# Will this change to a Trainium2 kernel pass its check?

The kernel runs 3 model parts in a row (gemma, jetmoe, whisper) on the 8 cores of one Trainium2 chip. It is written with Tile and Bass and kept as a source tree under src/, which a build step joins into one file. The check builds it, runs it in the instruction-level simulator with the race detector on, and compares the outputs with a reference. The source before the change passes.

## The change

~~~diff
--- a/src/common/exchange.py
+++ b/src/common/exchange.py
@@ -81,7 +81,7 @@
         self._sent()
         self.unread.append((lane, EVERY_PAIR, [src for _, src in every]))
         return Arrival(self, slot, EVERY_PAIR, [dst for dst, _ in every])
-    def root(self, place, src, landing, tracked=False, settle=False):
+    def root(self, place, src, landing, tracked=False):
         slot, lane, topology = self.arrivals.pop(0), None if tracked else self._lane(), self.net.topology
         self.unread_by_root += [] if tracked else [(lane, src)]
         for arm, rank in topology.arms(POOL):
@@ -93,9 +93,13 @@
             self.cc.remote_dma(
                 place(rank), src, remote_sem=slot, pid=root.pnc, routing_id=root.rid, dma_engine_mask=mask, **how
             )
-            for sent_on, source in self.unread_by_root if settle else ():
-                self.cc.wait_inc(sent_on, mask.bit_count(), acquire_for_writing=[source])
         self._sent()
+    def settle_root(self):
+        for arm, rank in self.net.topology.arms(POOL):
+            if rank:
+                count = self.net.topology.engines(arm, 0).bit_count()
+                for sent_on, source in self.unread_by_root:
+                    self.cc.wait_inc(sent_on, count, acquire_for_writing=[source])
     def _settle_oldest(self):
         lane, count, sources = self.unread.pop(0)
         self.cc.wait_inc(lane, count, acquire_for_writing=sources, block_collective=True)
--- a/src/jetmoe/combine.py
+++ b/src/jetmoe/combine.py
@@ -62,7 +62,7 @@
             return near[ts(rank % 2, OWN), rank // 2, :]
         return far[0][ts(rank - IN_SBUF[i], OWN), :]
     landing = [near[:], *(rows[:, :] for rows in far)]
-    k.ex.root(place, near[0:OWN, 0, :], landing, settle=i == len(BATCHES) - 1)
+    k.ex.root(place, near[0:OWN, 0, :], landing)
 def store(k, i):
     cols, n = batch_columns(i), IN_SBUF[i] * QOWN
     out = k.out[:, cols].rearrange("(b q) f -> b q f", b=TB)
--- a/src/jetmoe/order.py
+++ b/src/jetmoe/order.py
@@ -108,6 +108,8 @@
     sum_batch(k, LAST)
     collect(k, LAST)
 def end(k):
+    k.map.free("rows", "early", "arrive")
+def settle(k):
     k.ex.settle()
-    k.map.free("rows", "early", "send", "arrive")
+    k.ex.settle_root()
 
--- a/src/schedule.py
+++ b/src/schedule.py
@@ -10,7 +10,7 @@
 from src.jetmoe.loads import load_gates, load_ring, weight_pieces
 from src.jetmoe.order import (
     begin_start, collect_first, end, fall_back, first_part, fourth_part, gate_projection, gather, last_rows, last_sums,
-    last_tiles, load_counts, rows, second_part, shared_tile, third_part, turn_half, up_projection,
+    last_tiles, load_counts, rows, second_part, settle, shared_tile, third_part, turn_half, up_projection,
 )
 from src.jetmoe.plan import add_slots, place_gates, place_last_bank, place_ring
 from src.whisper.config import D as D_WHISPER
@@ -102,14 +102,17 @@
     collect_first(j)
     background(w)
 def whisper(j, w):
+    def expert_layer_end():
+        last_sums(j)
+        end(j)
+        place_late(w)
     place_small(w)
-    first_norm(w, lambda: last_sums(j))
-    end(j)
-    place_late(w)
-    self_attention(w)
+    first_norm(w)
+    self_attention(w, expert_layer_end)
     first_residual(w)
     store(j, 0)
     queries(w)
+    settle(j)
     store(j, 1)
     store(j, 2)
     cross_half(w)
--- a/src/whisper/order.py
+++ b/src/whisper/order.py
@@ -29,12 +29,12 @@
     k.bg = Background(k, kv_units(k), reads)
     k.late = late_loads(k)
     k.middle = middle_loads(k)
-def first_norm(k, meanwhile):
+def first_norm(k):
     ln1_normalize(k)
     k.bg.run("T00 T01")
     k.warm(3, 4)
     ln1_transpose(k)
-    meanwhile()
+    k.warm(5, 4)
     out = residual_columns(k)
     project_qkv(k, 0)
     project_qkv(k, 1)
@@ -42,14 +42,14 @@
     evacuate_qk(k)
     swap_c(k)
     project_qkv(k, 2)
-def self_attention(k):
+def self_attention(k, meanwhile):
     run = k.bg.run
     self_transposes(k)
     self_scores(k, 0)
     self_scores(k, 1)
     evacuate_v(k)
+    meanwhile()
     run("k_bias K00a K01a")
-    k.warm(2, 0)
     self_softmax(k, 0)
     self_softmax(k, 1)
     self_mix_transpose(k, (0, 1))
~~~

## Review

The diff moves last_sums and end of the expert layer and place_late of Whisper into self_attention, and the settling of the root sends after queries. What do the lines of the exchange class say about lanes and unread sends?

~~~text
$ cat -n src/common/exchange.py | sed -n '1,80p'
1	import concourse.bass as bass
2	from concourse.kernels.custom_comms import collective
3	from src.common.topology import Topology
4	from src.common.types import ALL, ALU, POOL, as_ap
5	RING = 42
6	EVERY_PAIR = 16
7	def _dims(n):
8	    return " ".join("abcd"[:n])
9	def slots(n):
10	    return dict(repeat=f"R p {_dims(n)} -> S p R {_dims(n)}")
11	def stacked(n):
12	    return dict(repeat=f"R p {_dims(n)} -> S (R p) {_dims(n)}")
13	def dealt(n):
14	    return dict(rearrange=f"R (S p) {_dims(n)} -> S (R p) {_dims(n)}")
15	class Arrival:
16	    def __init__(self, block, slot, count, landing):
17	        self.block, self.slot, self.count, self.landing = block, slot, count, landing
18	    def wait(self):
19	        self.block.cc.wait_inc(self.slot, self.count, acquire=self.landing)
20	class Exchange:
21	    STREAMS = 4
22	    def __init__(self, tc):
23	        self.tc, self.nc = tc, tc.nc
24	        self.topology = Topology(tc)
25	        self.opened = 0
26	    def open(self, outs, sends, lanes, ledger=False):
27	        block = Block(self, f"stream{self.opened % self.STREAMS}", outs, sends, lanes, ledger, first=not self.opened)
28	        self.opened += 1
29	        return block
30	    def sum_to_owners(self, parts, mine):
31	        collective(self.tc, "ReduceScatter", ALU.add, ALL, ins=[parts], outs=[mine])
32	class Block:
33	    def __init__(self, net, stream, outs, sends, lanes, ledger, first):
34	        self.net, self.nc, self.ledger = net, net.nc, ledger
35	        n = RING if first else sends + lanes
36	        self.block = net.tc.collective(
37	            replica_groups=ALL, shared_outs=[as_ap(o) for o in outs], sems=n, stream=stream
38	        )
39	        self.cc = self.block.__enter__()
40	        slots = list(self.cc.sems)[n - sends - lanes :]
41	        self.arrivals, self.lanes = slots[:sends], slots[sends:]
42	        self.unread = []
43	        self.unread_by_root = []
44	    @property
45	    def last_send(self):
46	        return self.cc.last_trigger
47	    def _sent(self):
48	        if self.block is not None:
49	            self.block.__exit__(None, None, None)
50	            self.block = None
51	    def _lane(self):
52	        if self.ledger:
53	            return self.lanes[0]
54	        lane = self.lanes.pop(0)
55	        self.lanes.append(lane)
56	        while any(u[0] is lane for u in self.unread):
57	            self._settle_oldest()
58	        return lane
59	    def everyone(self, dst, src, tracked=False, **pattern):
60	        slot, how = self.arrivals.pop(0), {}
61	        if not tracked:
62	            lane = how["local_sem"] = self._lane()
63	            self.unread.append((lane, self.nc.gpsimd.remote_dma_broadcast_local_sem_inc, [src]))
64	        count = self.cc.remote_dma_broadcast_einops(dst, src, remote_sem=slot, **how, **pattern)
65	        self._sent()
66	        return Arrival(self, slot, count, [dst])
67	    def both(self, piece):
68	        return self.swap(lambda parity: [(flip, [piece(parity)]) for flip in (1, 0)])
69	    def swap(self, moves):
70	        slot, lane, topology = self.arrivals.pop(0), self._lane(), self.net.topology
71	        for arm, rank in topology.arms(POOL):
72	            chosen, transfers = moves(rank % 2), []
73	            for n, (flip, pieces) in enumerate(chosen):
74	                peer = topology.peer(arm, rank ^ flip).pa
75	                to = [([src], [bass.Dst(dst, rid=peer.rid, pnc=peer.pnc, write_sem=slot.sem)]) for dst, src in pieces]
76	                mask = topology.share(arm, rank ^ flip, n, len(chosen))
77	                copy = dict(pieces=to, alu_op=bass.HOSTGEN_ALU_COPY)
78	                transfers.append(bass.RemoteDMATransfer(dma_engine_mask=mask, **copy))
79	            self.cc.remote_dma_fused(transfers, local_sem=lane)
80	        every = [piece for parity in range(2) for _, pieces in moves(parity) for piece in pieces]
~~~

Lines 52 to 58 of src/common/exchange.py show that a lane comes from a rotating list, or is the first one with ledger set. Hazards: the count met by the root waits, and the send memory, which end no longer frees. What do root, settle and _settle_oldest do with the shared lanes?

~~~text
$ cat -n src/common/exchange.py | sed -n '80,125p'
80	        every = [piece for parity in range(2) for _, pieces in moves(parity) for piece in pieces]
81	        self._sent()
82	        self.unread.append((lane, EVERY_PAIR, [src for _, src in every]))
83	        return Arrival(self, slot, EVERY_PAIR, [dst for dst, _ in every])
84	    def root(self, place, src, landing, tracked=False, settle=False):
85	        slot, lane, topology = self.arrivals.pop(0), None if tracked else self._lane(), self.net.topology
86	        self.unread_by_root += [] if tracked else [(lane, src)]
87	        for arm, rank in topology.arms(POOL):
88	            if not rank:
89	                self.cc.wait_inc(slot, topology.root_increments, acquire=landing)
90	                continue
91	            root, mask = topology.peer(arm, 0).pa, topology.engines(arm, 0)
92	            how = {} if tracked else {"local_sem": lane}
93	            self.cc.remote_dma(
94	                place(rank), src, remote_sem=slot, pid=root.pnc, routing_id=root.rid, dma_engine_mask=mask, **how
95	            )
96	            for sent_on, source in self.unread_by_root if settle else ():
97	                self.cc.wait_inc(sent_on, mask.bit_count(), acquire_for_writing=[source])
98	        self._sent()
99	    def _settle_oldest(self):
100	        lane, count, sources = self.unread.pop(0)
101	        self.cc.wait_inc(lane, count, acquire_for_writing=sources, block_collective=True)
102	    def release(self, tile):
103	        name = tile[:].tensor.name
104	        while any(src.tensor.name == name for u in self.unread for src in u[2]):
105	            self._settle_oldest()
106	    def settle(self):
107	        if self.ledger:
108	            total, sources = sum(u[1] for u in self.unread), [src for u in self.unread for src in u[2]]
109	            self.unread = [(self.lanes[0], total, sources)]
110	        while self.unread:
111	            self._settle_oldest()
~~~

Lines 84 to 98 show that the old root waits stood inside the last root call, on the ranks other than 0; lines 106 to 111 settle only the other sends. Which tiles are sent, and what do the lines of the combine file do in order?

~~~text
$ cat -n src/jetmoe/combine.py | sed -n '1,80p'
1	from src.common.exchange import dealt
2	from src.common.handover import store_on_root
3	from src.common.matmul import copy, product, turn_out
4	from src.common.types import ACT, ALU, BF16, DVE, F32, P, SP, ts
5	from src.jetmoe.config import BATCHES, CAP, E, GROUPS, IN_SBUF, OWN, QOWN, SUM_BANKS, TB, WIN, batch_columns, in_batch
6	def owned_mask(k):
7	    k.mask_own = k.map.tile("route", "mask_own", [OWN, E], BF16)
8	    k.nc.vector.tensor_scalar(k.mask_own[:], k.gates_own[:], 0.0, None, ALU.not_equal)
9	def owned_products(k):
10	    for i, (lhsT, rhs) in enumerate(((k.own_before[:], k.total[:]), (k.lower[0:OWN, 0:OWN], k.mask_own[:]))):
11	        product(k.nc, k.route_ps[0:OWN, 32 + i * E : 32 + (i + 1) * E], lhsT, rhs)
12	def owned_positions(k):
13	    k.own_pos = k.map.tile("route", "own_pos", [OWN, 2, E], F32)
14	    copy(k.nc, DVE, k.own_pos[:].rearrange("m a e -> m (a e)"), k.route_ps[0:OWN, 32 : 32 + 2 * E])
15	def weigh_rows(k):
16	    nc, tile = k.nc, k.map.tile
17	    ext, loc, r1, weight = (tile("route", name, [OWN, E], F32) for name in ("ext", "loc", "r1", "weight"))
18	    nc.vector.tensor_scalar(ext[:], k.own_pos[:, 0, :], float(CAP - WIN), 0.0, ALU.subtract, ALU.max)
19	    nc.vector.tensor_tensor(loc[:], k.own_pos[:, 1, :], ext[:], ALU.add)
20	    nc.vector.scalar_tensor_tensor(r1[:], loc[:], 1.0, k.mask_own[:], ALU.add, ALU.mult)
21	    copy(nc, DVE, weight[:], k.gates_own[:])
22	    k.q = tile("route", "q", [OWN, 2, E, 16], BF16)
23	    index = k.iota1[0:OWN, 0:WIN].rearrange("p (u r) -> p u r", u=2)
24	    for e in range(E):
25	        nc.vector.tensor_scalar(
26	            k.q[:, :, e, :], index, r1[:, e : e + 1], weight[:, e : e + 1], ALU.is_equal, ALU.mult
27	        )
28	def weigh_turn(k):
29	    turn_out(k, "weigh", ACT, k.weigh[:], [k.q[:, u].rearrange("p e r -> p (e r)") for u in range(2)])
30	def send_rows(k, i):
31	    return k.ex.everyone(k.y_recv[i][:], k.y_send[i][:], tracked=i == 0, **dealt(2))
32	def sum_places(k, g):
33	    width, (_, at) = GROUPS[g][1] * P // len(SUM_BANKS[g]), in_batch(g)
34	    for n, (name, b) in enumerate(SUM_BANKS[g].items()):
35	        yield slice(at + n * width, at + (n + 1) * width), k.bank[b][0:OWN, 0:width], name
36	def start_sums(k, g):
37	    at = batch_columns(in_batch(g)[0]).start
38	    for cols, ob, _ in sum_places(k, g):
39	        sx = k.sx[:, at + cols.start : at + cols.stop]
40	        k.nc.tensor.matmul(ob, k.pair[:], sx, start=True, stop=False, skip_group_check=True)
41	def finish_sums(k, g):
42	    rows = k.y_recv[in_batch(g)[0]]
43	    for cols, ob, _ in sum_places(k, g):
44	        for u in range(2):
45	            k.nc.tensor.matmul(
46	                ob, k.weigh[:, u, :], rows[:, u, cols], start=False, stop=u == 1, skip_group_check=True
47	            )
48	def copy_sums(k, g):
49	    for cols, ob, name in sum_places(k, g):
50	        k.last_sum = copy(k.nc, DVE if name == "vector" else ACT, k.near[in_batch(g)[0]][0:OWN, 0, cols], ob)
51	def sum_batch(k, i):
52	    for g in BATCHES[i]:
53	        start_sums(k, g)
54	    k.arrivals[i].wait()
55	    for g in BATCHES[i]:
56	        finish_sums(k, g)
57	        copy_sums(k, g)
58	def collect(k, i):
59	    near, far = k.near[i], k.far[i]
60	    def place(rank):
61	        if rank < IN_SBUF[i]:
62	            return near[ts(rank % 2, OWN), rank // 2, :]
63	        return far[0][ts(rank - IN_SBUF[i], OWN), :]
64	    landing = [near[:], *(rows[:, :] for rows in far)]
65	    k.ex.root(place, near[0:OWN, 0, :], landing, settle=i == len(BATCHES) - 1)
66	def store(k, i):
67	    cols, n = batch_columns(i), IN_SBUF[i] * QOWN
68	    out = k.out[:, cols].rearrange("(b q) f -> b q f", b=TB)
69	    near = [(out[b, 0:n, :].rearrange("(a q) f -> q a f", q=2 * QOWN), k.near[i][b:P:TB, :, :]) for b in range(TB)]
70	    far = [(out[:, n:P, :], rows[:, :].rearrange("(q b) f -> b q f", b=TB)) for rows in k.far[i]]
71	    store_on_root(k, {SP: near + far})
~~~

How many sends and lanes are opened, and where does the plan of the expert layer place send, rows, early, arrive and the other regions?

~~~text
$ cat -n src/jetmoe/plan.py | sed -n '1,80p'
1	from src.common.arena import Space
2	from src.common.ring import Ring
3	from src.common.types import F32, I32, N_CORES, P
4	from src.jetmoe.config import (
5	    BATCHES, CAP, D, DSL, E, FSJ, FSL, IN_SBUF, ND, NF, N_BANKS, OWN, PIECE, RING, T, TB, batch_width,
6	)
7	def place_gates(k):
8	    k.gates = k.map.tile("gates", "gates", [P, TB, E])
9	    k.gT16 = k.map.tile("gates", "gT16", [P, ND])
10	def place_early(k):
11	    m: Space = k.map
12	    k.ws = m.tile("shared", "ws", [P, 2, ND, FSL])
13	    k.wsd = m.tile("shared", "wsd", [P, FSJ, DSL])
14	    k.gates_own = m.tile("early", "gates_own", [OWN, E])
15	    k.lower = m.tile("early", "lower", [P, P])
16	    k.iota1 = m.tile("early", "iota1", [P, CAP], F32)
17	    k.before = m.tile("early", "before", [P, E + 1])
18	    k.pair = m.tile("early", "pair", [P, OWN])
19	    k.is_mine = m.tile("early", "is_mine", [P, E], F32)
20	    k.total = m.tile("early", "total", [P, E])
21	    k.gT = m.tile("early", "gT", [P, ND], F32)
22	    k.pos1 = m.tile("early", "pos1", [P, TB, E], F32)
23	    k.pick = m.tile("early", "pick", [P, TB, CAP])
24	    k.starts = m.tile("early", "starts", [1, E + 1], I32)
25	    k.weigh = m.tile("early", "weigh", [P, 2, OWN])
26	    k.groups = m.tile("early", "groups", [P, N_CORES + 1])
27	    k.limit = m.tile("early", "limit", [N_CORES + 1, 1], F32)
28	    k.flag = m.tile("early", "flag", [1, 1], I32)
29	    k.ssq = m.tile("early", "ssq", [P, TB], F32)
30	    k.rstd = m.tile("early", "rstd", [P, TB], F32)
31	def place_ring(k):
32	    k.ring = Ring(k.sems, RING)
33	def add_slots(k, end):
34	    for n in range(len(k.ring.slots), end):
35	        k.ring.slots.append(k.map.tile(f"slot{n}", f"slot{n}", [P, PIECE]))
36	def place_start(k):
37	    m = k.map
38	    k.xT = m.tile("xT", "xT", [P, ND, T])
39	    k.sx = m.tile("rows", "sx", [P, D])
40	    k.hT = m.tile("rows", "hT", [P, ND, CAP])
41	    k.hsT = m.tile("rows", "hsT", [P, 2, T])
42	    k.s_send = m.tile("rows", "s_send", [P, TB, DSL])
43	    k.slot_rstd = m.tile("rows", "slot_rstd", [P, CAP], F32)
44	    k.hs_last = m.tile("rows", "hs_last", [P, FSL])
45	    k.sg_last = m.tile("rows", "sg_last", [P, FSL], F32)
46	    k.bank = [None, *(m.bank("all", [P, 512], turn=i) for i in range(1, N_BANKS))]
47	def place_last_bank(k):
48	    k.bank[0] = k.map.bank("all", [P, 512])
49	def place_experts(k):
50	    m = k.map
51	    k.hs_all = m.tile("hs_all", "hs_all", [P, FSJ, T])
52	    k.y_recv = [m.tile("arrive", f"y_recv{i}", [P, 2, batch_width(i)]) for i in range(len(BATCHES))]
53	    k.near, k.far = [], []
54	    for i, in_sbuf in enumerate(IN_SBUF):
55	        n, rows = batch_width(i), T - in_sbuf * OWN
56	        k.near.append(m.tile("near", f"near{i}", [P, in_sbuf // 2, n]))
57	        k.far.append([k.nc.dram_tensor(f"far{i}", [rows, n], k.near[i].dtype)] if rows else [])
58	    k.sg = m.tile("sg", "sg", [P, NF, CAP], F32)
59	def place_routed(k):
60	    k.map.free("xT")
61	    k.hid = k.map.tile("routed", "hid", [P, NF, CAP])
62	    k.yw = k.map.tile("routed", "yw", [P, ND, 2, N_CORES, 16])
63	def place_send(k):
64	    k.map.free("shared")
65	    k.y_send = [k.map.tile("send", f"y_send{i}", [P, 2, batch_width(i)]) for i in range(len(BATCHES))]
66	def open_exchange(k, *hand_over):
67	    landing = [k.hs_all, k.sx[0:OWN, :], *k.y_recv, *k.near, *(far for fars in k.far for far in fars), *hand_over]
68	    k.ex = k.net.open(landing, sends=3 + 2 * len(BATCHES) + len(hand_over) * 2, lanes=7)
~~~

Lines 63 to 65 of src/jetmoe/plan.py place y_send in the space send, which the changed end no longer frees; the exchange opens 7 lanes. What stands in the order file of whisper around first_norm and self_attention?

~~~text
$ cat -n src/whisper/order.py | sed -n '1,80p'
1	from src.common.order import Background, look_back
2	from src.common.spread import feature_columns
3	from src.common.types import P
4	from src.whisper.columns import co_projection, o_projection, residual
5	from src.whisper.config import NK
6	from src.whisper.cross_attn import (
7	    cross_mix, cross_norm, cross_out, cross_q, cross_q_tiles, cross_qc_tile, cross_scores, cross_softmax,
8	    cross_spread, cross_transpose, fold_cq, spread_cq, swap_cq,
9	)
10	from src.whisper.cross_kv import kv_units, reads, swap_k, swap_v
11	from src.whisper.layer_norm import ln1_normalize, ln1_transpose
12	from src.whisper.loads import late_loads, middle_loads
13	from src.whisper.mlp import (
14	    down, exchange_partials, final_residual, fold_up, gather_output, mlp, reduce_columns, store,
15	)
16	from src.whisper.prologue import clear_middle_head, constants, core_registers, qkv_bias, residual_columns, row_tables
17	from src.whisper.self_attn import (
18	    evacuate_qk, evacuate_v, gather_mix_c, gather_mix_o, project_qkv, self_mix_c, self_mix_o, self_mix_transpose,
19	    self_scores, self_softmax, self_transposes, self_transposes_c, swap_c,
20	)
21	def before_x(k):
22	    k.nc.scalar.preload_act_table_set("natural_log_exp_and_others")
23	    constants(k)
24	    core_registers(k)
25	def spread_vectors(k):
26	    feature_columns(k, k.rowsA, k.lnA, k.map.bank("ln_rows", [P, NK, 2]))()
27	    qkv_bias(k)
28	def background(k):
29	    k.bg = Background(k, kv_units(k), reads)
30	    k.late = late_loads(k)
31	    k.middle = middle_loads(k)
32	def first_norm(k, meanwhile):
33	    ln1_normalize(k)
34	    k.bg.run("T00 T01")
35	    k.warm(3, 4)
36	    ln1_transpose(k)
37	    meanwhile()
38	    out = residual_columns(k)
39	    project_qkv(k, 0)
40	    project_qkv(k, 1)
41	    out()
42	    evacuate_qk(k)
43	    swap_c(k)
44	    project_qkv(k, 2)
45	def self_attention(k):
46	    run = k.bg.run
47	    self_transposes(k)
48	    self_scores(k, 0)
49	    self_scores(k, 1)
50	    evacuate_v(k)
51	    run("k_bias K00a K01a")
52	    k.warm(2, 0)
53	    self_softmax(k, 0)
54	    self_softmax(k, 1)
55	    self_mix_transpose(k, (0, 1))
56	    k.warm(1, 0)
57	    self_mix_o(k)
58	    gather_mix_o(k)
59	    run("K00b")
60	    self_transposes_c(k)
61	    run("T10")
62	    self_scores(k, 2)
63	    run("T11")
64	    self_softmax(k, 2)
65	    run("K01b T20")
66	    self_mix_transpose(k, (2,))
67	    k.warm(1, 4)
68	    self_mix_c(k)
69	    gather_mix_c(k)
70	    row_tables(k)
71	    clear_middle_head(k)
72	    run("K10 K11 T21")
73	    k.stream.behind(k.middle[0], k.last)
74	def first_residual(k):
75	    run = k.bg.run
76	    run("M0 own K20")
77	    k.res1 = residual(k, "residual", k.xb, 4, 0, "res1")
78	    o_projection(k, lambda: run("K21 T30"), lambda: run("T31"))
79	    k.stream.behind(k.middle[1], k.sums_sent)
80	def queries(k):
~~~

Which files make up src/?

~~~text
$ wc -l src/*
     1 src/NAME
   206 src/build.py
    52 src/common/arena.py
    25 src/common/constants.py
    32 src/common/context.py
   111 src/common/exchange.py
    15 src/common/handover.py
    47 src/common/matmul.py
    58 src/common/norms.py
    48 src/common/order.py
   155 src/common/plan.py
    24 src/common/registers.py
    56 src/common/ring.py
    36 src/common/spread.py
    19 src/common/steps.py
    67 src/common/stream.py
    25 src/common/topology.py
    22 src/common/types.py
    43 src/gemma/attention.py
    29 src/gemma/config.py
    27 src/gemma/down.py
    54 src/gemma/loads.py
    46 src/gemma/mlp.py
    42 src/gemma/oproj.py
   105 src/gemma/order_attention.py
    84 src/gemma/order_mlp.py
    75 src/gemma/plan.py
    75 src/gemma/qkv.py
    71 src/jetmoe/combine.py
    63 src/jetmoe/config.py
    56 src/jetmoe/dispatch.py
   115 src/jetmoe/down.py
    30 src/jetmoe/loads.py
   112 src/jetmoe/order.py
    95 src/jetmoe/overflow.py
    68 src/jetmoe/plan.py
    79 src/jetmoe/route.py
    85 src/jetmoe/routed.py
    61 src/jetmoe/shared.py
    17 src/main.py
   122 src/schedule.py
    59 src/whisper/columns.py
    25 src/whisper/config.py
   111 src/whisper/cross_attn.py
    92 src/whisper/cross_kv.py
    31 src/whisper/layer_norm.py
    38 src/whisper/loads.py
    98 src/whisper/mlp.py
   150 src/whisper/order.py
   103 src/whisper/plan.py
    73 src/whisper/prologue.py
    61 src/whisper/self_attn.py
  3394 total
~~~

The diff and the whisper order lines show that place_late now runs behind evacuate_v in self_attention. Hazards: a tile used before it is placed, slots of late loads, banks, and lanes shared between exchanges. What does src/common/plan.py fix as byte ranges?

~~~text
$ cat -n src/common/plan.py | sed -n '1,80p'
1	SBUF_BYTES = 212_832
2	BANK_BYTES = 2048
3	N_BANKS = 8
4	def _stack(base, sizes):
5	    spans = {}
6	    for name, size in sizes.items():
7	        spans[name] = (base, size)
8	        base += size
9	    return spans
10	def _end(spans, name):
11	    return sum(spans[name])
12	_GEMMA = _stack(
13	    0,
14	    {
15	        "hid0": 18432,
16	        "hid1": 18432,
17	        "hid2": 18432,
18	        "hid3": 18432,
19	        "wo": 9216,
20	        "h2": 18432,
21	        "wr": 9216,
22	        "w0": 24576,
23	        "w1": 24576,
24	        "w2": 24576,
25	        "work": 22400,
26	        "keep": 4288,
27	        "gates": 256,
28	    },
29	)
30	_ALL = {"const": (_end(_GEMMA, "gates"), 1568)}
31	_GEMMA["w1_down"] = (_GEMMA["w1"][0], 8064)
32	_GEMMA["rows"] = (_GEMMA["w2"][0], 18432)
33	_GEMMA["mine"] = (_end(_GEMMA, "rows"), 4736)
34	def _slots(*places):
35	    spans = [(_GEMMA[name][0] + offset + 8192 * i, 8192) for name, offset, count in places for i in range(count)]
36	    return {f"slot{i}": span for i, span in enumerate(spans)}
37	_JETMOE = {
38	    **_slots(("w1", 8064, 2), ("wr", 0, 1), ("hid0", 0, 2), ("hid1", 0, 2), ("hid2", 0, 2), ("hid3", 0, 2)),
39	    "shared": (_GEMMA["work"][0], 16896),
40	    "early": (_GEMMA["work"][0] + 16896, 5504),
41	    "gates": _GEMMA["gates"],
42	    "route": (_GEMMA["h2"][0], 4512),
43	    "hidden": (_GEMMA["h2"][0], 3200),
44	    "zeros": (_GEMMA["wr"][0] + 8192, 1024),
45	    "hs_all": (_GEMMA["hid3"][0] + 16384, 11264),
46	    "arrive": (_GEMMA["h2"][0], 8192),
47	    "near": (_GEMMA["h2"][0] + 8192, 10240),
48	    "xT": (_GEMMA["w0"][0], 16384),
49	    "routed": (_GEMMA["w0"][0], 16384),
50	    "rows": (_GEMMA["w0"][0] + 16384, 16256),
51	    "sg": (_GEMMA["rows"][0], 14784),
52	    "temp": (_GEMMA["mine"][0], 3584),
53	    "keep": _GEMMA["keep"],
54	    "send": (_GEMMA["work"][0], 8192),
55	    "dense_a": (_GEMMA["hid3"][0] + 16384, 11264),
56	    "dense_b": (_GEMMA["rows"][0], 11264),
57	    "dense_w": (_GEMMA["h2"][0], 18432),
58	}
59	def _on(name, offset, size):
60	    return (_JETMOE[name][0] + offset, size)
61	_WHISPER = {
62	    "x": (_end(_JETMOE, "temp"), 2560),
63	    "load1": _on("sg", 0, 18432),
64	    "load2": _on("hs_all", 0, 11264),
65	    "load3": _on("shared", 8192, 8704),
66	    "keep": _on("keep", 0, 4288),
67	    "temp": _on("temp", 0, 3584),
68	    "w_mid": _on("slot5", 0, 18432),
69	    "w_up": _on("slot7", 0, 18432),
70	    "w_down": _on("slot3", 0, 18432),
71	    "memT": _on("slot9", 0, 16384),
72	    "kv": _on("routed", 0, 16384),
73	    "land": _on("slot0", 0, 16384),
74	    "small": _on("slot2", 0, 8192),
75	    "residual": _on("early", 0, 5504),
76	    "late1": _on("rows", 0, 12288),
77	    "residual2": _on("rows", 12288, 3968),
78	    "late2": _on("arrive", 0, 8192),
79	}
80	PLAN = {"all": _ALL, "gemma": _GEMMA, "jetmoe": _JETMOE, "whisper": _WHISPER}
~~~

What do the remaining lines of the same file fix, among them the last banks?

~~~text
$ cat -n src/common/plan.py | sed -n '81,155p'
81	BANKS = {
82	    "gemma": {
83	        "xT": (0, 1, 6),
84	        "k": 2,
85	        "v": 3,
86	        "q": (4, 5),
87	        "rot": 7,
88	        "scores": 6,
89	        "pT": 1,
90	        "mix": 7,
91	        "g_a2": 0,
92	        "g_m2": 2,
93	        "y": (2, 3),
94	        "row_y": 1,
95	        "row_x": 7,
96	        "row_z": 0,
97	        "sum_y": 0,
98	        "sum_x": 6,
99	        "sum_z": 0,
100	        "x1T": 0,
101	        "r2": 6,
102	        "w_gate": (4, 2),
103	        "w_up": (5, 3),
104	        "w_gate_section": (0, 2, 4),
105	        "w_up_section": (1, 3, 5),
106	        "y2": (6, 7),
107	    },
108	    "jetmoe": {
109	        "route": 5,
110	        "weigh": 4,
111	        "all": tuple(range(N_BANKS)),
112	        "x_turned": 6,
113	        "shared": 0,
114	        "shared_turned": 6,
115	        "shared_rows": (6, 7),
116	        "gathered": (1, 2, 3, 4, 5, 7),
117	        "dense": (1, 2, 3, 6),
118	        "cut": ({"vector": 0, "scalar": 1}, {"vector": 2, "scalar": 3}, {"vector": 4}, {"scalar": 5}),
119	        "turned": ((6, 7), (6, 7), (6, 7), (6, 7)),
120	        "sums": ({"vector": 0, "scalar": 1}, {"vector": 2, "scalar": 3}, {"vector": 2}, {"scalar": 3}),
121	    },
122	    "whisper": {
123	        "ln_rows": 5,
124	        "b_qkv": 4,
125	        "hT": (7, 5),
126	        "x_own": 4,
127	        "qk": 6,
128	        "v": 7,
129	        "qkT": 5,
130	        "qkcT": 7,
131	        "self_scores": (6, 5, 7),
132	        "self_pT": 6,
133	        "self_mix": 5,
134	        "memT": (0, 1),
135	        "kv": (2, 3, 4),
136	        "kv_last": (6, 7),
137	        "columns": (5, 6),
138	        "gram": 7,
139	        "cq_rows": 0,
140	        "cq_gb": 5,
141	        "cq": 7,
142	        "cqT": 7,
143	        "cqcT": 5,
144	        "cross_scores": (0, 3),
145	        "cross_pT": (0, 1, 3, 4),
146	        "norm": 0,
147	        "cross_mix": (2, 5),
148	        "upgb": 4,
149	        "x2T": 7,
150	        "up": (0, 1, 2, 3, 4),
151	        "spread3": 6,
152	        "down": (7, 5, 0),
153	        "reduce": 4,
154	    },
155	}
~~~

In what order does the second half of the schedule run, from line 80 on?

~~~text
$ cat -n src/schedule.py | sed -n '80,122p'
80	    load_ring(j, RING, None)
81	    up_projection(j)
82	def jetmoe_to_whisper(j, w):
83	    def hand_on(k, i):
84	        cols = batch_columns(i)
85	        n = min(cols.stop, D_WHISPER) - cols.start
86	        if n > 0:
87	            to_everyone(k.ex, w.x_landing, slice(cols.start, cols.start + n), k.near[i][0:OWN:TB, 0, 0:n])
88	    rows(j)
89	    place_first(w)
90	    load_first(w)
91	    w.warm = Warm(w, j.warm.zeros)
92	    before_x(w)
93	    for i in range(LAST):
94	        sum_batch(j, i)
95	        hand_on(j, i)
96	    handed_on = j.last_sum
97	    last_rows(j)
98	    spread_vectors(w)
99	    place_middle(w)
100	    load_second(w, handed_on)
101	    open_exchange(w)
102	    collect_first(j)
103	    background(w)
104	def whisper(j, w):
105	    place_small(w)
106	    first_norm(w, lambda: last_sums(j))
107	    end(j)
108	    place_late(w)
109	    self_attention(w)
110	    first_residual(w)
111	    store(j, 0)
112	    queries(w)
113	    store(j, 1)
114	    store(j, 2)
115	    cross_half(w)
116	    whisper_mlp(w)
117	def run_program(g, j, w):
118	    gemma(g, j)
119	    gemma_to_jetmoe(g, j)
120	    jetmoe(g, j, w)
121	    jetmoe_to_whisper(j, w)
122	    whisper(j, w)
~~~

The schedule and the diff show that last_sums, end and place_late now come before k_bias K00a. The space rows, freed at the new end without a settle, holds s_send, hT and hsT. Which sends read from those tiles?

~~~text
$ cat -n src/jetmoe/shared.py | sed -n '1,61p'
1	from src.common.matmul import accumulate, copy, turn
2	from src.common.steps import step
3	from src.common.types import ACT, AF, ALU, BF16, F32, N_CORES, P, ts
4	from src.jetmoe.config import DSL, FSA, FSB, FSJ, FSL, ND, OWN, TB
5	def shared_bank(k):
6	    return k.bank[k.map.banks("shared")]
7	def shared_products(k, b):
8	    out = shared_bank(k)[:, 0 : 2 * FSL].rearrange("p (n f) -> p n f", n=2)
9	    accumulate(k.nc, out, [(k.xT[:, j, ts(b, P)], k.ws[:, :, j, :]) for j in range(ND)])
10	def shared_activate(k, b, p=None):
11	    nc, bank = k.nc, shared_bank(k)
12	    rs = k.rstd[:, b : b + 1]
13	    def by_block(ap):
14	        return ap.rearrange("p (i j) -> p j i", j=FSJ)
15	    def activate():
16	        return nc.scalar.activation(sg[:], bank[:, 0:FSL], AF.Silu, scale=rs)
17	    def multiply():
18	        out, up = hs[:].rearrange("p (j i) -> p j i", j=FSJ), by_block(bank[:, FSL : 2 * FSL])
19	        return nc.vector.scalar_tensor_tensor(out, up, rs, by_block(sg[:]), ALU.mult, ALU.mult)
20	    sg = k.map.tile("hidden", f"sg{b}", [P, FSL], F32) if p is None else k.sg_last
21	    hs = k.map.tile("hidden", f"hs{b}", [P, FSL], BF16) if p is None else k.hs_last
22	    sem = p and p.tile3
23	    step(nc.scalar, [], activate, sem)
24	    step(nc.vector, [(sem, 1)] if p else [], multiply, sem)
25	    return hs
26	def turned_place(k):
27	    return k.bank[k.map.banks("shared_turned")][:].bitcast(BF16)[:, 0 : 2 * P]
28	def shared_turn(k, b, hs, p=None):
29	    nc, tb, sem = k.nc, turned_place(k), p and p.tile3
30	    moves = [(tb[:, 0:P], hs[:, 0:FSA]), (tb[0:FSB, P : 2 * P], hs[:, FSA:FSL])]
31	    def copies():
32	        copy(nc, ACT, k.hsT[:, 0, ts(b, P)], tb[:, 0:P])
33	        return copy(nc, ACT, k.hsT[0:FSB, 1, ts(b, P)], tb[0:FSB, P : 2 * P])
34	    step(nc.tensor, [(sem, 2)] if p else [], lambda: turn(nc, k.const.ident, moves), sem)
35	    step(nc.scalar, [(sem, 3)] if p else [], copies, sem)
36	def shared_gather(k):
37	    nj = P // 16
38	    return [
39	        k.ex.everyone(
40	            k.hs_all[:, js, :], src, tracked=True, repeat="R (j i) f -> S (R i) j f", sizes={"j": js.stop - js.start}
41	        )
42	        for src, js in ((k.hsT[:, 0, :], slice(0, nj)), (k.hsT[0:FSB, 1, :], slice(nj, FSJ)))
43	    ]
44	def shared_down_place(k, b):
45	    banks = k.map.banks("shared_rows")
46	    return k.bank[banks[b % len(banks)]][:, 0:DSL]
47	def shared_down_products(k, p, b):
48	    if b > 1:
49	        k.nc.tensor.wait_ge(p.sent, b - 1)
50	    for j in range(FSJ):
51	        mm = k.nc.tensor.matmul(
52	            shared_down_place(k, b), k.hs_all[:, j, ts(b, P)], k.wsd[:, j, :], start=j == 0, stop=j == FSJ - 1,
53	        )
54	        p.signal(mm, *[p.summed] * (j == FSJ - 1))
55	def take_shared_rows(k, p):
56	    for b in range(TB):
57	        rows, place = k.s_send[:, b, :], shared_down_place(k, b)
58	        step(k.nc.scalar, [(p.summed, b + 1)], lambda: k.nc.scalar.copy(rows, place), p.sent)
59	def shared_rows_exchange(k):
60	    sx = k.sx[0:OWN, :].rearrange("m (r f) -> m r f", r=N_CORES)
61	    k.ex.everyone(sx, k.s_send[:], tracked=True, rearrange="R (S i) b f -> S (i b) R f").wait()
~~~

What sizes do the configuration lines give for the batches and the banks?

~~~text
$ cat -n src/jetmoe/config.py | sed -n '1,63p'
1	from src.common.matmul import Accumulators
2	from src.common.plan import BANKS
3	from src.common.types import EIGHT, N_CORES, P
4	T = 512
5	TB = T // P
6	D = 2048
7	ND = D // P
8	E = 8
9	F = 2816
10	NF = F // P
11	FS = 1408
12	FSL = FS // N_CORES
13	FSA, FSB = P, FSL - P
14	FSJ = FSL // 16
15	DSL = D // N_CORES
16	OWN = T // N_CORES
17	QOWN = OWN // TB
18	EPS = 1e-5
19	CAP = 168
20	WIN = 32
21	STRIDE = 170
22	PER_BANK = 3
23	SUMS = Accumulators(PER_BANK, CAP, STRIDE)
24	N_BANKS = 8
25	UNIT = 2048
26	PIECE = 2 * UNIT
27	N_PIECES = ND * F // PIECE
28	BLOCKS_PER_PIECE = PIECE // P
29	RING = 11
30	EARLY = 5
31	BLOCKS_BEFORE = 11
32	GROUPS = ((0, 6), (6, 4), (10, 3), (13, 3))
33	N_GROUPS = len(GROUPS)
34	DOWN_BANKS = ((0, 3), (3, 3), (6, 2), (8, 2), (10, 3), (13, 3))
35	CUT_BANKS, TURN_BANKS, SUM_BANKS = (BANKS["jetmoe"][name] for name in ("cut", "turned", "sums"))
36	BATCHES = ((0,), (1,), (2, 3))
37	LAST = 2
38	IN_SBUF = (2, 4, 8)
39	DOWN = (
40	    [(r, 2, 0, 16) for r in range(0, 10, 2)]
41	    + [(r, 4, 0, 6) for r in range(10, 22, 4)]
42	    + [(r, 6, 6, 4) for r in range(10, 22, 6)]
43	    + [(r, 4, 10, 6) for r in range(10, 22, 4)]
44	)
45	COMPLETE = (7, 9, 12, 12)
46	SEND_BEHIND = 2 * N_PIECES + COMPLETE[1]
47	def input_shard_spec():
48	    return {
49	        "w_gate": (EIGHT, None, None),
50	        "w_up": (EIGHT, None, None),
51	        "w_down": (EIGHT, None, None),
52	        "w_sg": (None, EIGHT),
53	        "w_su": (None, EIGHT),
54	        "w_sd": (None, EIGHT),
55	    }
56	def batch_columns(i):
57	    first, (last, n) = GROUPS[BATCHES[i][0]][0], GROUPS[BATCHES[i][-1]]
58	    return slice(first * P, (last + n) * P)
59	def batch_width(i):
60	    return batch_columns(i).stop - batch_columns(i).start
61	def in_batch(g):
62	    i = next(i for i, groups in enumerate(BATCHES) if g in groups)
63	    return i, GROUPS[g][0] * P - batch_columns(i).start
~~~

The configuration gives LAST the groups 2 and 3, hence banks 2 and 3. How does the handover file send to everyone, untracked or not?

~~~text
$ cat -n src/common/handover.py | sed -n '1,15p'
1	from src.common.exchange import stacked
2	from src.common.types import ACT, POOL, SP
3	def in_place(tiles, width):
4	    return [tile[:].rearrange("p r c -> p (r c)")[:, 0:width] for tile in tiles]
5	def to_everyone(block, landing, cols, rows):
6	    block.everyone(landing[:, cols], rows, **stacked(1)).wait()
7	def store_on_root(k, by_engine):
8	    queues = {SP: k.nc.sync, ACT: k.nc.scalar, POOL: k.nc.gpsimd}
9	    engines = {**by_engine, SP: None}
10	    for _, rank in k.net.topology.arms(*engines):
11	        if rank:
12	            continue
13	        for engine, moves in by_engine.items():
14	            for dst, src in moves:
15	                queues[engine].dma_start(out=dst, in_=src)
~~~

Sends go through everyone untracked in to_everyone, so lanes count 1 (y_send1) + 2 (hand_on) + 1 (y_send2) + 3 (roots) = 7, the number opened. K units take banks 2 to 4 when run, which is after last_sums.

## Verdict

1. The change moves last_sums, end and place_late behind evacuate_v, and moves the waits for local sends behind queries, in the new functions settle and settle_root; the settle switch of root goes.
2. Counts: jetmoe/plan.py:68 opens 7 lanes. Untracked sends are y_send1, two hand_on sends, y_send2 and three roots, 7 in total, so each lane has one send. settle_root names the same engines(arm, 0) count per arm; the slots of Whisper's exchange were opened before in both versions.
3. Memory: send is no longer freed, and lies at work 0 to 8192, while load3 starts at shared + 8192, so the claim blocks nothing. near is not claimed by Whisper. rows holds s_send and hsT, whose sends are tracked (shared.py:40, 61). early is claimed again by residual at order.py:77, after end; arrive lies under late2, and place_late comes after end.
4. Banks: the last sums use k.bank[2] and k.bank[3]. Before meanwhile, Whisper takes 0, 1 and 4 to 7; kv (2, 3, 4) is taken when k_bias, K00a and K01a run, after it.
5. Order: the swap before the last root needs no last sum; arrivals wait for sends issued earlier.
6. The heaviest risk is the late root markers; no write of near follows them.

Forecast: passes.

## The check

~~~text
tile_stack_gemma_jetmoe_whisper_b.py: 50 modules, 3248 lines
Relative error of output 0 in the simulator: 7.878e-03
Relative error of output 1 in the simulator: 8.921e-03
Relative error of output 2 in the simulator: 1.002e-02
1 passed
~~~

## What the pass rests on

The check passed, so the moved sums kept their order. Safety seems to rest on last_sums standing ahead of the K units, which take banks 2 to 4. Where do the vector units of whisper take their banks?

~~~text
$ grep -rnE 'bank\(|def |k_bias|v_bias' src/whisper/prologue.py
8:def core_registers(k):
15:def constants(k):
27:def clear_middle_head(k):
30:def row_tables(k):
42:def qkv_bias(k):
43:    ps = k.map.bank("b_qkv", [T, 3, CW])
46:def own_columns(k, m):
48:def residual_columns(k):
49:    pt = k.map.bank("x_own", [80, 2, T], BF16)
52:def vector_units(k, bank):
54:    def k_bias():
55:        ps = bank([P, 3])
61:    def norms():
62:        return feature_columns(k, k.rowsB, k.lnB, bank([P, NK, 4]))
63:    def own():
64:        ps = bank([80, 2, 7])
69:    def v_bias():
70:        ps = bank([P, 320])
73:    return dict(k_bias=k_bias, norms=norms, own=own, v_bias=v_bias)
~~~

What do the lines of the tile library say when a tile waits for a slot held by a tile that is used later?

~~~text
$ grep -rnE 'waiting for tile slot|tile slot|used after release|after it was released|released tile|overlapping tile' lib/concourse
(library or docs, not printed)
~~~

The vector units show that k_bias takes its bank at line 55 when run; the second grep did not show the slot rule. How do the lines of tile.py treat a tile at a fixed offset that overlaps another whose use follows?

~~~text
$ grep -rnE '[Oo]verlap|offset=|auto.?release|released|last (use|access)' lib/concourse/tile.py
(library or docs, not printed)
~~~

The grep in tile.py did not show how a tile at a fixed offset waits for one used later. The bank order between last_sums and the K units is the choice to test. How does the build treat last sums traced after k_bias has taken bank 2?

meanwhile() stands ahead of run("k_bias K00a K01a") in self_attention. It guards PSUM banks 2 and 3: last_sums accumulates groups 2 and 3 in k.bank[2] and k.bank[3], old jetmoe tiles, and k_bias and K00a take whisper tiles of the kv cycle (2, 3, 4) at the same offsets. With the two lines swapped, the new tiles wait for a release that comes after the last use of the old tiles, while those uses are traced behind them. The build should likely stop in a deadlock on the tile slot.

~~~diff
--- a/src/whisper/order.py
+++ b/src/whisper/order.py
@@ -48,8 +48,8 @@
     self_scores(k, 0)
     self_scores(k, 1)
     evacuate_v(k)
+    run("k_bias K00a K01a")
     meanwhile()
-    run("k_bias K00a K01a")
     self_softmax(k, 0)
     self_softmax(k, 1)
     self_mix_transpose(k, (0, 1))
~~~

Likely a deadlock at the build, in the text of Tile's scheduler: the kv tile on bank 2 should wait for the release of the jetmoe bank tile, whose last sums are traced behind it. No simulator run should happen.

~~~text
tile_stack_gemma_jetmoe_whisper_b.py: 50 modules, 3248 lines
E   concourse.bass_interp.DeadlockException: Deadlock detected!
E   Tile whisper_kv_129_8197 (needed by I-8198, InstMatmult from src/common/matmul.py:12) is waiting for a slot of tag 'offset=4096 bytes=2048 bufs=1 align_bytes=32' of pool 'psum' (bufs=1); all of that tag's slots are held by jetmoe_all_105_4102.
E   If the tiles on a line above must be live at the same time, raise bufs= for their tag or give some of them another tag.
E   If tiles on the same bytes must be live at the same time, give one of them other bytes, for example with offset= or a larger ring window.
Core 0 deadlocked waiting for tile slot whisper_kv_129_8197 (space=PSUM, bytes=262144, tag=Some("offset=4096 bytes=2048 bufs=1 align_bytes=32_psum_98")) in I-8198
(cores stuck: [0]; every core's waits and its program are in check.log)
1 failed
~~~

## Why

The last sums accumulate in k.bank[2] and k.bank[3]; k_bias, K00a and K01a take tiles of Whisper's kv cycle, banks 2, 3 and 4. The change moves the sums to meanwhile() in src/whisper/order.py, still ahead of run("k_bias K00a K01a"), and passed. With only those two lines swapped, Tile's scheduler deadlocked at the build: whisper_kv_129_8197, at offset 4096 (bank 2), waited for the slot held by jetmoe_all_105_4102. The runs do not isolate bank 3, the lanes, the later settle and settle_root, or the send space left unfreed.

In these runs the kernel passed where the last sums on banks 2 and 3 were traced before k_bias, K00a and K01a, and the build deadlocked where they were traced after them.

Read before the verdict: src/common/exchange.py:1-80, src/common/exchange.py:80-125, src/jetmoe/combine.py:1-80, src/jetmoe/plan.py:1-80, src/whisper/order.py:1-80, src/common/plan.py:1-80, src/common/plan.py:81-155, src/schedule.py:80-122, src/jetmoe/shared.py:1-61, src/jetmoe/config.py:1-63, src/common/handover.py:1-15.
